# Will this change to a Trainium2 kernel pass its check?

The kernel runs 3 model parts in a row (retnet, t5enc, opt) on the 8 cores of one Trainium2 chip. It is written with Tile and Bass and kept as a source tree under src/, which a build step joins into one file. The check builds it, runs it in the instruction-level simulator with the race detector on, and compares the outputs with a reference. The source before the change passes.

## The change

~~~diff
--- a/src/common/gather.py
+++ b/src/common/gather.py
@@ -5,5 +5,6 @@
     out, slot = flat.rearrange("p (r f) -> p r f", r=CORES), env.exchange.slot()
     count = env.exchange.gather(out, mine.rearrange("p k t -> p (k t)"), slot)
     env.exchange.arrived(slot, count, out)
+    env.stream.yield_to(env.hidden[chunk.home])
     return Gathered(flat.rearrange("p (r k t) -> p r k t", r=CORES, k=KT), chunk)
 
--- a/src/common/loom.py
+++ b/src/common/loom.py
@@ -26,6 +26,9 @@
         for stage in stages:
             for us in stage:
                 self.step(us)
+    def some(self, stage, steps):
+        for _ in range(steps):
+            self.step(next(stage))
     def braid(self, *shares):
         live = [[0.0, total, stage] for stage, total in shares]
         while live:
--- a/src/common/stream.py
+++ b/src/common/stream.py
@@ -27,6 +27,7 @@
 class Stream:
     def __init__(self, env, loads):
         self.env, self.waiting, self.live, self.head, self.count = env, list(loads), [], 0, 0
+        self.behind = None
         self.lanes = [env.tc.alloc_semaphore(f"weights{i}") for i in range(LANES)]
     def room(self, need):
         if not self.live:
@@ -46,10 +47,17 @@
             self.issue(load)
             self.live.append(load)
     def issue(self, load):
-        lane = self.lanes[self.count % LANES]
+        nc, lane, tiles = self.env.nc, self.lanes[self.count % LANES], [load.tile]
         self.count += 1
-        with self.env.tc.tile_critical(name="weights", done={(lane, DONE): [load.tile]}):
-            self.env.nc.sync.dma_start(out=load.tile, in_=load.view()).then_inc(lane, DONE)
+        if self.behind is not None:
+            tiles.append(self.behind)
+        with self.env.tc.tile_critical(name="weights", done={(lane, DONE): tiles}):
+            if self.behind is not None:
+                nc.sync.keepalive_nop([nc.sync.lower_ap(self.behind)])
+            nc.sync.dma_start(out=load.tile, in_=load.view()).then_inc(lane, DONE)
+        self.behind = None
+    def yield_to(self, tile):
+        self.behind = tile
     def free(self, load):
         load.freed = True
         while self.live and self.live[0].freed:
--- a/src/common/vectors.py
+++ b/src/common/vectors.py
@@ -1,8 +1,8 @@
 from src.common.kinds import BF16, F32, P
 GROUPS = (
     ("retnet_g_a", 1, 16), ("retnet_g_m", 1, 16), ("t5enc_g_a", 1, 16), ("t5enc_g_m", 1, 16),
-    ("opt_g_a", 2, 16), ("opt_b_a", 2, 16),
-    ("opt_g_m", 2, 16), ("opt_b_m", 2, 16), ("opt_b_o", 2, 16), ("opt_b_down", 2, 16),
+    (None, 4, 16),
+    ("opt_g_a", 2, 16), ("opt_b_a", 2, 16), ("opt_g_m", 2, 16), ("opt_b_m", 2, 16), ("opt_b_o", 2, 16), ("opt_b_down", 2, 16),
     ("opt_b_up", 2, 8), ("opt_b_q", 2, 2), ("opt_b_k", 2, 2), ("opt_b_v", 2, 2),
 )
 class Vectors:
@@ -19,7 +19,7 @@
         nc.vector.memset(rows_in, 0.0)
         for name, layers, rows in GROUPS:
             first = self.where[name][0] - b * P
-            if 0 <= first < P:
+            if name and 0 <= first < P:
                 src = env.ins[name]
                 src = src.rearrange("l (m p) -> (l m) p", p=P) if layers > 1 else src.rearrange("(m p) -> m p", p=P)
                 nc.scalar.dma_start(out=rows_in[first : first + layers * rows, :], in_=src)
@@ -28,6 +28,10 @@
         turned = self.env.arena.bank(self.bank, [P, P], BF16)
         self.env.nc.tensor.transpose(turned, rows_in, self.env.const.identity)
         self.env.nc.vector.tensor_copy(self.cols[:, b * P : (b + 1) * P], turned)
+    def later(self, b):
+        rows_in = self.load(b)
+        yield 12.0
+        self.turn(b, rows_in)
     def get(self, name, layer=0):
         first, rows = self.where[name]
         return self.cols[:, first + layer * rows : first + (layer + 1) * rows]
--- a/src/retnet/ingest.py
+++ b/src/retnet/ingest.py
@@ -40,6 +40,7 @@
     for j in range(chunk.tiles):
         src = env.ins["retnet_x"][chunk.tile_cols(j), :].rearrange("(r t) f -> r t f", r=CORES)
         nc.gpsimd.dma_start(out=rows[j * GRAIN : (j + 1) * GRAIN, :], in_=src[bass.ds(pid, 1), :, :].rearrange("r t f -> (r t) f"))
+    yield 8.0
     turned = arena.bank(bank, [P, KT, chunk.own], BF16)
     for k in range(KT):
         nc.tensor.transpose(turned[:, k, :], rows[:, k * P : (k + 1) * P], env.const.identity[: chunk.own, : chunk.own])
--- a/src/retnet/layer.py
+++ b/src/retnet/layer.py
@@ -5,29 +5,28 @@
 from src.common.project_out import partial_sums
 from src.common.residual import streams
 from src.common.settle import to_hidden, to_layer
-from src.retnet import ingest, mlp, project, tables
+from src.retnet import ingest, mlp, project
 from src.retnet.config import CHUNKS, EPS
 from src.retnet.plan import VT, Buffers, Weights
 from src.retnet.retention import Retention
+from src.retnet.tables import Tables
 NORM_BANK, STAT_BANK, OUT_BANK = 7, 6, 6
 class Retnet:
     def __init__(self, env, weights):
         self.env, self.w, self.bufs = env, weights, Buffers(env)
         self.evac, self.x = Evac(env.nc), streams(env, CHUNKS)
-        self.turn = Banks(env.arena, (4, 5, 6))
+        self.turn, self.tables = Banks(env.arena, (4, 5, 6)), Tables(env, self.bufs)
         self.hidden, self.attention = [None, None], [None, None]
         self.first, self.second = [None, None], [None, None]
     def gain(self, name):
         return self.env.vectors.get(name)
-    def tables(self):
-        tables.rotation(self.env, self.bufs, self.turn)
-        tables.decay(self.env, self.bufs)
+    def own_stream(self):
+        for c in CHUNKS:
+            yield from ingest.own_rows(self.env, c, self.x[c.index], 7)
     def load_rows(self, c):
         return ingest.load_rows(self.env, c)
     def ingest(self, c, rows):
         self.hidden[c.index] = yield from ingest.normed(self.env, c, rows, self.gain("retnet_g_a"), self.turn, self.evac)
-    def own_rows(self, c):
-        return ingest.own_rows(self.env, c, self.x[c.index], 7)
     def project(self, c, part):
         h, banks, last = self.hidden[c.index], self.env.banks, c is CHUNKS[-1]
         if part in ("q", "k"):
--- a/src/retnet/tables.py
+++ b/src/retnet/tables.py
@@ -1,25 +1,30 @@
 from src.common.kinds import ACT, ALU, BF16, F32, I32, P
 from src.retnet.config import KEY_SCALE, TOKENS
-def rotation(env, bufs, banks):
-    nc = env.nc
-    for i, (name, out) in enumerate((("retnet_cos", bufs.cos), ("retnet_sin", bufs.sin))):
-        rows = env.arena.sbuf("att", [P, TOKENS // P, P], BF16, bufs.temp + i * 1536)
-        nc.scalar.dma_start(out=rows, in_=env.ins[name].rearrange("(n p) c -> p n c", p=P))
-        turned = banks.take([P, TOKENS], BF16)
-        for n in range(TOKENS // P):
-            nc.tensor.transpose(turned[:, n * P : (n + 1) * P], rows[:, n, :], env.const.identity)
-        nc.vector.tensor_copy(out, turned)
-def decay(env, bufs):
-    nc = env.nc
-    gap = env.arena.sbuf("att", [P, TOKENS], I32, bufs.temp)
-    nc.gpsimd.iota(gap, pattern=[[1, TOKENS]], base=0, channel_multiplier=-1)
-    wide = env.arena.sbuf("att", [P, TOKENS], F32, bufs.temp + 4 * TOKENS)
-    nc.vector.tensor_scalar(wide, gap, 0, None, op0=ALU.max)
-    rate = env.arena.sbuf("att", [P, 1], BF16, bufs.temp + 8 * TOKENS)
-    nc.scalar.dma_start(out=rate, in_=env.ins["retnet_log_decay"][:].partition_broadcast(P))
-    rate32 = env.arena.sbuf("att", [P, 1], F32, bufs.temp + 8 * TOKENS + 32)
-    nc.vector.tensor_copy(rate32, rate)
-    nc.scalar.activation(wide, wide, ACT.Exp, scale=rate32)
-    nc.vector.tensor_scalar(wide, wide, KEY_SCALE, None, op0=ALU.mult)
-    nc.gpsimd.affine_select(bufs.fade, wide, pattern=[[1, TOKENS]], compare_op=ALU.is_ge, fill=0.0, base=0, channel_multiplier=-1)
+class Tables:
+    def __init__(self, env, bufs):
+        self.env, self.bufs = env, bufs
+        tile = lambda shape, dtype, at: env.arena.sbuf("att", shape, dtype, bufs.temp + at)
+        self.rows = [tile([P, TOKENS // P, P], BF16, i * 1536) for i in range(2)]
+        self.gap, self.wide = tile([P, TOKENS], I32, 3072), tile([P, TOKENS], F32, 3072 + 4 * TOKENS)
+        self.rate, self.rate32 = tile([P, 1], BF16, 9216), tile([P, 1], F32, 9248)
+    def load(self):
+        nc, ins = self.env.nc, self.env.ins
+        for rows, name in zip(self.rows, ("retnet_cos", "retnet_sin")):
+            nc.scalar.dma_start(out=rows, in_=ins[name].rearrange("(n p) c -> p n c", p=P))
+        nc.scalar.dma_start(out=self.rate, in_=ins["retnet_log_decay"][:].partition_broadcast(P))
+        nc.gpsimd.iota(self.gap, pattern=[[1, TOKENS]], base=0, channel_multiplier=-1)
+    def rotation(self, banks):
+        nc = self.env.nc
+        for rows, out in zip(self.rows, (self.bufs.cos, self.bufs.sin)):
+            turned = banks.take([P, TOKENS], BF16)
+            for n in range(TOKENS // P):
+                nc.tensor.transpose(turned[:, n * P : (n + 1) * P], rows[:, n, :], self.env.const.identity)
+            nc.vector.tensor_copy(out, turned)
+    def decay(self):
+        nc, wide = self.env.nc, self.wide
+        nc.vector.tensor_scalar(wide, self.gap, 0, None, op0=ALU.max)
+        nc.vector.tensor_copy(self.rate32, self.rate)
+        nc.scalar.activation(wide, wide, ACT.Exp, scale=self.rate32)
+        nc.vector.tensor_scalar(wide, wide, KEY_SCALE, None, op0=ALU.mult)
+        nc.gpsimd.affine_select(self.bufs.fade, wide, pattern=[[1, TOKENS]], compare_op=ALU.is_ge, fill=0.0, base=0, channel_multiplier=-1)
 
--- a/src/schedule.py
+++ b/src/schedule.py
@@ -39,36 +39,35 @@
     ret = Retnet(env, weights[0])
     env.stream = Stream(env, [x for w in weights for x in w.loads])
     rows = [ret.load_rows(a)]
+    gains = vectors.load(0)
+    ret.tables.load()
     env.stream.pump(1)
     rows.append(ret.load_rows(b))
     env.stream.pump()
-    first = vectors.load(0)
-    vectors.turn(0, first)
+    vectors.turn(0, gains)
     loom.run(ret.ingest(a, rows[0]))
-    ret.tables()
+    ret.tables.rotation(ret.turn)
     loom.braid((ret.project(a, "q"), 6.3), (ret.ingest(b, rows[1]), 3.2))
-    loom.run(ret.project(a, "k"), ret.project(a, "v"), ret.project(a, "gate"))
     env.pid = env.nc.gpsimd.partition_id()
-    for c in LONG:
-        ret.own_rows(c)
-    for i in (1, 2):
-        vectors.turn(i, vectors.load(i))
-    loom.run(ret.scores(a), ret.project(b, "q"), ret.mix(a))
+    loom.spawn(ret.own_stream())
+    loom.run(ret.project(a, "k"))
+    ret.tables.decay()
+    loom.run(ret.project(a, "v"), ret.project(a, "gate"), ret.scores(a), ret.project(b, "q"), ret.mix(a))
     norm = loom.spawn(ret.head_norm(a))
-    loom.run(ret.project(b, "k"))
+    loom.run(ret.project(b, "k"), ret.project(b, "v"))
     loom.join(norm)
     loom.run(ret.project_out(a))
     to_a = loom.spawn(ret.settle(a))
-    loom.run(ret.project(b, "v"), ret.project(b, "gate"), ret.scores(b))
+    for i in (1, 2):
+        loom.spawn(vectors.later(i))
+    loom.run(ret.project(b, "gate"), ret.scores(b), ret.mix(b))
+    norm = loom.spawn(ret.head_norm(b))
     up = ret.up(a, loom.join(to_a))
-    loom.step(next(up))
-    loom.run(ret.mix(b))
-    norm = loom.spawn(ret.head_norm(b))
-    loom.run(up)
+    loom.some(up, 3)
     loom.join(norm)
     loom.run(ret.project_out(b))
     to_b = loom.spawn(ret.settle(b))
-    loom.run(ret.down(a))
+    loom.run(up, ret.down(a))
     done_a = loom.spawn(ret.finish(a))
     loom.run(ret.up(b, loom.join(to_b)), ret.down(b))
     done_b = loom.spawn(ret.finish(b))
@@ -85,28 +84,50 @@
     for part in "kv":
         loom.run(t5.project(b, hid, part, env.banks))
     loom.braid((t5.attend(a), 20), (t5.project(b, hid, "q", side), 6.3))
-    loom.run(t5.project_out(a, side))
+    attend = t5.attend(b)
+    out = t5.project_out(a, side)
+    for _ in range(8):
+        loom.some(out, 2)
+        loom.some(attend, 1)
     to_a = loom.spawn(t5.settle(a))
-    loom.run(t5.attend(b), t5.project_out(b, side))
+    loom.run(out, attend, t5.project_out(b, side))
     to_b = loom.spawn(t5.settle(b))
     loom.run(t5.gated(a, loom.join(to_a), env.banks), t5.down(a, env.banks))
     done_a = loom.spawn(t5.finish(a))
-    loom.run(t5.gated(b, loom.join(to_b), env.banks), t5.down(b, env.banks))
-    done_b = loom.spawn(t5.finish(b))
-    hidden = loom.join(done_a)
+    loom.run(t5.gated(b, loom.join(to_b), env.banks))
+    opt_layers(env, weights[1:], t5, done_a)
+def opt_layers(env, weights, t5, done):
+    loom = env.loom
+    a, b = SHORT
+    hidden = loom.join(done)
     bufs = opt_plan.Buffers(env)
-    for i in range(2):
-        hidden = opt_layer(env, Opt(env, i, weights[1 + i], t5.opt_x, bufs), hidden)
+    filler = t5.down(LONG[1], env.banks)
+    first, second = (Opt(env, i, weights[i], t5.opt_x, bufs) for i in range(2))
+    for part in "kvq":
+        loom.run(first.project(a, hidden[0], part))
+    loom.braid((first.attend(a), 8), (all_parts(first, b, hidden[1]), 6.3))
+    loom.run(first.project_out(a))
+    to_a = loom.spawn(first.settle(a))
+    loom.braid((first.attend(b), 4), (take(filler, 5), 5))
+    loom.run(first.project_out(b))
+    to_b = loom.spawn(first.settle(b))
+    loom.run(filler)
+    loom.spawn(t5.finish(LONG[1]))
+    hidden = mlp(loom, first, (to_a, to_b))
+    tasks = []
+    for c in SHORT:
+        loom.run(all_parts(second, c, loom.join(hidden[c.index])), second.attend(c), second.project_out(c))
+        tasks.append(loom.spawn(second.settle(c)))
+    mlp(loom, second, tasks)
     while loom.tasks:
         loom.join(loom.tasks[0])
-def opt_layer(env, opt, hidden):
-    loom, tasks = env.loom, []
-    for c in SHORT:
-        h = hidden[c.index] if not hasattr(hidden[c.index], "gen") else loom.join(hidden[c.index])
-        for part in "kvq":
-            loom.run(opt.project(c, h, part))
-        loom.run(opt.attend(c), opt.project_out(c))
-        tasks.append(loom.spawn(opt.settle(c)))
+def all_parts(opt, c, hidden):
+    for part in "kvq":
+        yield from opt.project(c, hidden, part)
+def take(stage, steps):
+    for _ in range(steps):
+        yield next(stage)
+def mlp(loom, opt, tasks):
     out = []
     for c in SHORT:
         loom.run(opt.up(c, loom.join(tasks[c.index])), opt.down(c))
~~~

## Review

The change moves stages in src/schedule.py, adds yields and a shared waiting tile for weight loads. Question: what does src/schedule.py look like up to line 80 before the change, and which engines and banks does it hand out?

~~~text
$ cat -n src/schedule.py | sed -n '1,80p'
1	from contextlib import ExitStack
2	from src.common.arena import Arena, Banks
3	from src.common.boundary import SendRing
4	from src.common.consts import Consts
5	from src.common.env import Env
6	from src.common.exchange import Exchange
7	from src.common.kinds import BF16, CORES, ENGINES, KT, MODEL, P
8	from src.common.loom import Loom
9	from src.common.settle import Turn
10	from src.common.stream import Stream
11	from src.common.tokens import LONG, SHORT
12	from src.common.vectors import Vectors
13	from src.opt import plan as opt_plan
14	from src.opt.layer import Opt
15	from src.retnet import plan as retnet_plan
16	from src.retnet.layer import Retnet
17	from src.t5enc import plan as t5enc_plan
18	from src.t5enc.layer import T5enc
19	def run(tc, ins, outs):
20	    with ExitStack() as stack:
21	        arena = Arena(stack.enter_context(tc.sbuf_pool(name="arena", bufs=1)), stack.enter_context(tc.psum_pool(name="banks", bufs=1)))
22	        env = Env(tc, ins, outs, arena)
23	        flat = lambda name: arena.sbuf(name, [P, CORES * KT * 48], BF16)
24	        env.hidden, env.recv = [flat(f"hidden{c}") for c in range(2)], [flat(f"recv{c}") for c in range(2)]
25	        chunks = (LONG, LONG, SHORT)
26	        env.landing = [[env.nc.dram_tensor(f"rows{i}_{c.index}", [c.width, MODEL], BF16)[:, :] for c in chunks[i]] for i in range(3)]
27	        receives = [*env.hidden, *env.recv, *(t for pair in env.landing for t in pair)]
28	        env.exchange = stack.enter_context(Exchange(tc, receives, slots=80))
29	        stack.enter_context(tc.manual_schedule(engines=ENGINES))
30	        env.loom, env.turn, env.sends = Loom(), Turn(), SendRing(arena)
31	        env.banks = Banks(arena, (0, 1, 2, 3))
32	        program(env)
33	def program(env):
34	    loom = env.loom
35	    weights = [retnet_plan.Weights(env.ins), t5enc_plan.Weights(env.ins), *(opt_plan.Weights(env.ins, i) for i in range(2))]
36	    a, b = LONG
37	    env.const = Consts(env)
38	    env.vectors = vectors = Vectors(env, bank=7)
39	    ret = Retnet(env, weights[0])
40	    env.stream = Stream(env, [x for w in weights for x in w.loads])
41	    rows = [ret.load_rows(a)]
42	    env.stream.pump(1)
43	    rows.append(ret.load_rows(b))
44	    env.stream.pump()
45	    first = vectors.load(0)
46	    vectors.turn(0, first)
47	    loom.run(ret.ingest(a, rows[0]))
48	    ret.tables()
49	    loom.braid((ret.project(a, "q"), 6.3), (ret.ingest(b, rows[1]), 3.2))
50	    loom.run(ret.project(a, "k"), ret.project(a, "v"), ret.project(a, "gate"))
51	    env.pid = env.nc.gpsimd.partition_id()
52	    for c in LONG:
53	        ret.own_rows(c)
54	    for i in (1, 2):
55	        vectors.turn(i, vectors.load(i))
56	    loom.run(ret.scores(a), ret.project(b, "q"), ret.mix(a))
57	    norm = loom.spawn(ret.head_norm(a))
58	    loom.run(ret.project(b, "k"))
59	    loom.join(norm)
60	    loom.run(ret.project_out(a))
61	    to_a = loom.spawn(ret.settle(a))
62	    loom.run(ret.project(b, "v"), ret.project(b, "gate"), ret.scores(b))
63	    up = ret.up(a, loom.join(to_a))
64	    loom.step(next(up))
65	    loom.run(ret.mix(b))
66	    norm = loom.spawn(ret.head_norm(b))
67	    loom.run(up)
68	    loom.join(norm)
69	    loom.run(ret.project_out(b))
70	    to_b = loom.spawn(ret.settle(b))
71	    loom.run(ret.down(a))
72	    done_a = loom.spawn(ret.finish(a))
73	    loom.run(ret.up(b, loom.join(to_b)), ret.down(b))
74	    done_b = loom.spawn(ret.finish(b))
75	    t5enc_then_opt(env, weights[1:], ret.x, done_a, done_b)
76	def t5enc_then_opt(env, weights, x, done_a, done_b):
77	    loom = env.loom
78	    a, b = LONG
79	    t5 = T5enc(env, weights[0], x)
80	    side = Banks(env.arena, (6, 7))
~~~

The change inserts a blank group in the vector table and defers blocks 1 and 2. Question: how does src/common/vectors.py lay out the blocks, how many blocks exist, and does the constructor accept a name of None?

~~~text
$ cat -n src/common/vectors.py | sed -n '1,50p'
1	from src.common.kinds import BF16, F32, P
2	GROUPS = (
3	    ("retnet_g_a", 1, 16), ("retnet_g_m", 1, 16), ("t5enc_g_a", 1, 16), ("t5enc_g_m", 1, 16),
4	    ("opt_g_a", 2, 16), ("opt_b_a", 2, 16),
5	    ("opt_g_m", 2, 16), ("opt_b_m", 2, 16), ("opt_b_o", 2, 16), ("opt_b_down", 2, 16),
6	    ("opt_b_up", 2, 8), ("opt_b_q", 2, 2), ("opt_b_k", 2, 2), ("opt_b_v", 2, 2),
7	)
8	class Vectors:
9	    def __init__(self, env, bank):
10	        self.env, self.bank, self.where, row = env, bank, {}, 0
11	        for name, layers, rows in GROUPS:
12	            self.where[name] = (row, rows)
13	            row += layers * rows
14	        self.blocks = -(-row // P)
15	        self.cols = env.const.carve.tile([P, self.blocks * P], F32)
16	    def load(self, b):
17	        nc, env = self.env.nc, self.env
18	        rows_in = env.const.carve.tile([P, P], BF16)
19	        nc.vector.memset(rows_in, 0.0)
20	        for name, layers, rows in GROUPS:
21	            first = self.where[name][0] - b * P
22	            if 0 <= first < P:
23	                src = env.ins[name]
24	                src = src.rearrange("l (m p) -> (l m) p", p=P) if layers > 1 else src.rearrange("(m p) -> m p", p=P)
25	                nc.scalar.dma_start(out=rows_in[first : first + layers * rows, :], in_=src)
26	        return rows_in
27	    def turn(self, b, rows_in):
28	        turned = self.env.arena.bank(self.bank, [P, P], BF16)
29	        self.env.nc.tensor.transpose(turned, rows_in, self.env.const.identity)
30	        self.env.nc.vector.tensor_copy(self.cols[:, b * P : (b + 1) * P], turned)
31	    def get(self, name, layer=0):
32	        first, rows = self.where[name]
33	        return self.cols[:, first + layer * rows : first + (layer + 1) * rows]
~~~

vectors.py showed 348 rows and so 3 blocks after the change. The Tables class places its tiles at bufs.temp plus 0 to 9252 in region att. Question: what is temp in src/retnet/plan.py, which buffers lie above it, and in which order are the weights loaded?

~~~text
$ cat -n src/retnet/plan.py | sed -n '1,26p'
1	from src.common.arena import Carve
2	from src.common.kinds import BF16, F32, P
3	from src.common.stream import Panels
4	from src.retnet.config import CHUNKS, TOKENS, VALUE
5	VT, TILES = VALUE // P, TOKENS // P
6	class Weights:
7	    def __init__(self, ins):
8	        get = lambda w, width: Panels(ins[f"retnet_{w}"][:, :], width)
9	        self.q, self.k, self.v, self.gate = (get(w, 256) for w in ("w_q", "w_k", "w_v", "w_g"))
10	        self.o, self.up, self.down = get("w_o", 512), get("w_up", 256), get("w_down", 512)
11	        self.loads = [x for w in (self.q, self.k, self.v, self.gate, self.o, self.up, self.down) for x in w.loads]
12	class Buffers:
13	    def __init__(self, env):
14	        act = Carve(env.arena, "act")
15	        pair = lambda: [act.tile([P, TOKENS], BF16) for _ in range(2)]
16	        self.q, self.k = pair(), pair()
17	        self.v = act.tile([P, TILES, VALUE], BF16)
18	        self.gate = act.tile([P, VT, TOKENS], BF16)
19	        self.mix = [act.tile([P, VT, c.width], BF16) for c in CHUNKS]
20	        self.hid = [act.tile([P, VT, c.width], BF16) for c in CHUNKS]
21	        att = Carve(env.arena, "att")
22	        self.cos, self.sin = att.tile([P, TOKENS], BF16), att.tile([P, TOKENS], BF16)
23	        self.fade = att.tile([P, TOKENS], F32)
24	        self.temp = att.at
25	        self.rows = att.at + 10496
26	        self.squares = self.temp
~~~

The decay table is now built after project(a, k). Question: does src/retnet/project.py read fade, cos or sin, or write into the bytes above bufs.temp, before the decay step?

~~~text
$ cat -n src/retnet/project.py | sed -n '1,49p'
1	from src.common.kinds import ACT, ALU, F32, KT, P
2	from src.common.loom import pe_us
3	from src.common.mm import chain
4	from src.common.tokens import natural_order
5	from src.retnet.config import VALUE
6	def rotated(env, panels, hidden, out, bufs, banks, last):
7	    nc, arena, chunk = env.nc, env.arena, hidden.chunk
8	    panel, raw = panels.loads[0], []
9	    for half in range(2):
10	        bank = banks.take([P, chunk.width], F32)
11	        chain(nc, natural_order(bank, chunk.tiles), [(panel.tile[:, k, half::2], hidden.natural(k)) for k in range(KT)])
12	        raw.append(bank)
13	        if half == 0:
14	            yield pe_us(KT, chunk.width)
15	    if last:
16	        env.stream.free(panel)
17	    cos, sin = bufs.cos[:, chunk.cols], bufs.sin[:, chunk.cols]
18	    temp = [arena.sbuf("att", [P, chunk.width], F32, bufs.temp + i * 1536) for i in range(4)]
19	    nc.vector.tensor_tensor(temp[0], raw[0], cos, ALU.mult)
20	    nc.vector.tensor_tensor(temp[1], raw[1], sin, ALU.mult)
21	    nc.gpsimd.tensor_tensor(out[0][:, chunk.cols], temp[0], temp[1], ALU.subtract)
22	    nc.vector.tensor_tensor(temp[2], raw[1], cos, ALU.mult)
23	    nc.vector.tensor_tensor(temp[3], raw[0], sin, ALU.mult)
24	    nc.gpsimd.tensor_tensor(out[1][:, chunk.cols], temp[2], temp[3], ALU.add)
25	    yield pe_us(KT, chunk.width)
26	def values(env, panels, hidden, bufs, banks, last):
27	    nc, chunk = env.nc, hidden.chunk
28	    half = VALUE // 2
29	    for j in range(chunk.tiles):
30	        n = chunk.first_tile + j
31	        bank = banks.take([P, VALUE], F32)
32	        for side in range(2):
33	            chain(nc, bank[:, side * half : (side + 1) * half], [(hidden.block(k, j), panels.loads[side].tile[:, k, :]) for k in range(KT)])
34	            if last and j == chunk.tiles - 1:
35	                env.stream.free(panels.loads[side])
36	            yield pe_us(KT, half)
37	        stat = env.arena.sbuf("att", [P, 2], F32, bufs.temp + 6144 + n * 32)
38	        wide = env.arena.sbuf("att", [P, VALUE], F32, bufs.temp + 6400 + n % 2 * 2048)
39	        nc.scalar.activation(wide, bank, ACT.Copy, accum_out=stat[:, 0:1])
40	        nc.vector.tensor_scalar(stat[:, 1:2], stat[:, 0:1], 1.0 / VALUE, None, op0=ALU.mult)
41	        nc.gpsimd.tensor_scalar(bufs.v[:, n, :], wide, stat[:, 1:2], None, op0=ALU.subtract)
42	def gates(env, panels, hidden, bufs, banks, last):
43	    nc, chunk = env.nc, hidden.chunk
44	    for m in range(VALUE // P):
45	        bank = banks.take([P, chunk.width], F32)
46	        chain(nc, natural_order(bank, chunk.tiles), [(panels.column(k, m), hidden.natural(k)) for k in range(KT)])
47	        env.stream.used(panels, m, last)
48	        nc.scalar.activation(bufs.gate[:, m, chunk.cols], bank, ACT.Silu)
49	        yield pe_us(KT, chunk.width)
~~~

src/retnet/project.py line 18 puts four tiles at bufs.temp plus 0, 1536, 3072 and 4608, while the changed Tables keeps gap at bufs.temp plus 3072 until decay. Question: how does the documentation describe tiles that share bytes by offset and their release?

~~~text
$ grep -rnE 'offset=|overlap|stale|released' docs
(library or docs, not printed)
~~~

The widths of the overlapping tiles depend on the chunk. Question: what are width, tiles and first_tile for LONG and SHORT in src/common/tokens.py?

~~~text
$ cat -n src/common/tokens.py | sed -n '1,19p'
1	from src.common.kinds import CORES, KT, P
2	GRAIN = P // CORES
3	class Chunk:
4	    def __init__(self, index, first_tile, tiles, home, at=0):
5	        self.index, self.first_tile, self.tiles, self.home, self.at = index, first_tile, tiles, home, at
6	        self.first, self.width, self.own = first_tile * P, tiles * P, tiles * GRAIN
7	    def buffer(self, homes):
8	        return homes[self.home][:, self.at : self.at + KT * self.width]
9	    @property
10	    def cols(self):
11	        return slice(self.first, self.first + self.width)
12	    def tile_cols(self, j):
13	        return slice(self.first + j * P, self.first + (j + 1) * P)
14	LONG = (Chunk(0, 0, 3, 0), Chunk(1, 3, 3, 1))
15	SHORT = (Chunk(0, 0, 2, 0), Chunk(1, 2, 1, 0, 2 * P * KT))
16	def owner_order(ap, tiles):
17	    return ap.rearrange("p (s j t) -> p j s t", s=CORES, j=tiles)
18	def natural_order(ap, tiles):
19	    return ap.rearrange("p (j s t) -> p j s t", s=CORES, j=tiles)
~~~

The sizes of several att tiles are stated in TOKENS, others in VALUE or the chunk's width. Question: what values have TOKENS, VALUE and CHUNKS in src/retnet/config.py?

~~~text
$ cat -n src/retnet/config.py | sed -n '1,8p'
1	from src.common.tokens import LONG
2	CHUNKS = LONG
3	TOKENS = 768
4	KEY = 256
5	VALUE = 512
6	HIDDEN = 512
7	EPS, HEAD_EPS = 1e-6, 1e-5
8	KEY_SCALE = 0.0625
~~~

LONG is 384 columns wide, so temp[2] and temp[3] cover bytes 3072 to 6144 above bufs.temp, exactly those of gap. The grep pointed to docs/trainium-docs/programming-models/02-tile.md lines 48 and 50. Question: what happens when an overwritten tile is read later?

~~~text
$ cat -n docs/trainium-docs/programming-models/02-tile.md | sed -n '20,75p'
(library or docs, not printed)
~~~

Boundaries of LONG and SHORT chunks are now open together. Question: how does SendRing in src/common/boundary.py share the 15360 bytes of send?

~~~text
$ cat -n src/common/boundary.py | sed -n '1,49p'
1	from src.common.kinds import ALU, BF16, CORES, F32, KT, P
2	SEND_BYTES = 15360
3	FLIGHT_US = 4.0
4	class SendRing:
5	    def __init__(self, arena):
6	        self.arena, self.at = arena, 0
7	    def take(self, per, own):
8	        need = CORES * per * own * 2
9	        if self.at + need > SEND_BYTES:
10	            self.at = 0
11	        tile = self.arena.sbuf("send", [P, CORES, per, own], BF16, self.at)
12	        self.at += need
13	        return tile
14	class Boundary:
15	    def __init__(self, env, chunk, groups):
16	        self.env, self.chunk, self.groups, self.per = env, chunk, groups, KT // groups
17	        self.size = self.per * chunk.own
18	        whole, step = chunk.buffer(env.recv), CORES * self.size
19	        self.recv = [whole[:, g * step : (g + 1) * step].rearrange("p (r f) -> p r f", r=CORES) for g in range(groups)]
20	        self.slots = [env.exchange.slot() for _ in range(groups)]
21	        self.counts, self.sent = [0] * groups, [None] * groups
22	    def buffer(self):
23	        return self.env.sends.take(self.per, self.chunk.own)
24	    def send(self, g, tile):
25	        self.counts[g] = self.env.exchange.scatter(self.recv[g], tile.rearrange("p s i t -> p s (i t)"), self.slots[g])
26	        self.sent[g] = self.env.loom.clock
27	    def rows(self, g):
28	        return slice(g * self.per, (g + 1) * self.per)
29	    def add_to(self, x, bias, after):
30	        for g in range(self.groups):
31	            while self.sent[g] is None:
32	                yield 0.2
33	            yield max(0.0, self.sent[g] + FLIGHT_US - self.env.loom.clock)
34	            self.add_group(g, x, bias)
35	            if after:
36	                after(self.rows(g))
37	            yield 0.3
38	    def add_group(self, g, x, bias):
39	        nc, own, recv = self.env.nc, self.chunk.own, self.recv[g]
40	        self.env.exchange.arrived(self.slots[g], self.counts[g], recv)
41	        part = self.env.arena.sbuf("norm", [P, 4, self.size], F32, 0)
42	        nc.vector.tensor_tensor(part, recv[:, 0:4, :], recv[:, 4:8, :], ALU.add)
43	        nc.vector.tensor_tensor(part[:, 0:2, :], part[:, 0:2, :], part[:, 2:4, :], ALU.add)
44	        nc.vector.tensor_tensor(part[:, 0, :], part[:, 0, :], part[:, 1, :], ALU.add)
45	        mine = x[:, self.rows(g), :]
46	        nc.vector.tensor_tensor(mine, mine, part[:, 0, :].rearrange("p (k t) -> p k t", t=own), ALU.add)
47	        if bias is not None:
48	            cols = bias[:, self.rows(g)].unsqueeze(2).broadcast_to([P, self.per, own])
49	            nc.vector.tensor_tensor(mine, mine, cols, ALU.add)
~~~

02-tile.md line 48 showed that an overlapping tile's first write waits for the last use of the earlier one. Temp[2] is written on vector before gap is read on vector. Question: where does the documentation define the engine order under manual_schedule?

~~~text
$ grep -rnE manual_schedule docs/trainium-docs/programming-models/02-tile.md
(library or docs, not printed)
~~~

The new loom.some calls can run a generator out. Question: how many times does partial_sums in src/common/project_out.py yield, against the 16 steps now taken?

~~~text
$ cat -n src/common/project_out.py | sed -n '1,16p'
1	from src.common.kinds import CORES, F32, P
2	from src.common.loom import pe_us
3	from src.common.mm import chain
4	def partial_sums(env, panels, acts, boundary, banks, evac, last):
5	    nc, chunk = env.nc, boundary.chunk
6	    for g in range(boundary.groups):
7	        out = boundary.buffer()
8	        for i in range(boundary.per):
9	            m = g * boundary.per + i
10	            bank = banks.take([P, chunk.width], F32)
11	            chain(nc, bank, [(panels.column(k, m), acts[k]) for k in range(len(acts))])
12	            evac.copy(out[:, :, i, :], bank.rearrange("p (s t) -> p s t", s=CORES))
13	            env.stream.used(panels, m, last)
14	            if i == boundary.per - 1:
15	                boundary.send(g, out)
16	            yield pe_us(len(acts), chunk.width)
~~~

partial_sums yields KT times, so 16 single steps need KT of at least 16; 02-tile.md line 184 says listed engines keep the written order. Question: does ENGINES in src/common/kinds.py include the vector engine, and what is KT?

~~~text
$ cat -n src/common/kinds.py | sed -n '1,13p'
1	from concourse import mybir
2	BF16, F32, I32 = mybir.dt.bfloat16, mybir.dt.float32, mybir.dt.int32
3	ACT = mybir.ActivationFunctionType
4	ALU = mybir.AluOpType
5	AXIS_X, AXIS_XY = mybir.AxisListType.X, mybir.AxisListType.XY
6	ENGINE = mybir.EngineType
7	ENGINES = {ENGINE.PE, ENGINE.Activation, ENGINE.DVE, ENGINE.Pool, ENGINE.SP}
8	P = 128
9	CORES = 8
10	MODEL = 2048
11	KT = MODEL // P
12	def size_of(dtype):
13	    return mybir.dt.size(dtype)
~~~

src/common/kinds.py line 7 lists DVE in ENGINES, and KT is 2048/128 = 16. The deciding order is on DVE: temp[2] is written before gap is read, on shared bytes.

## Verdict

1. Tables keeps gap at bufs.temp + 3072, 4*768 = 3072 bytes long, so bytes 3072 to 6144. Load writes gap by iota on gpsimd; decay, which reads it on vector, now follows project(a, "q") and project(a, "k").
2. Before, tables() wrote and read gap and wide together, ahead of every project stage.
3. rotated (project.py line 18) puts temp[i] at bufs.temp + 1536*i, 384*4 = 1536 bytes each. Temp[2] (3072 to 4608) and temp[3] (4608 to 6144) cover gap, and vector writes both in project(a, "q").
4. 02-tile.md line 48: a tile's first write waits for the last use of tiles written earlier on its bytes. That use is decay's tensor_scalar on vector. ENGINES holds DVE and line 184 keeps the written order, so the write of temp[2] waits for an instruction behind it on its own queue. This is the weightiest risk: the build likely reports a deadlock.
5. Closed: wide (6144 to 9216) and rate (9216) lie above temp; rotation reads rows before project(a, "q"). Vectors: 64 + 64 + 192 + 28 = 348 rows, 3 blocks, no group crossing a block. project_out yields 16 times, as 8*2 steps take.
6. Open, weighed lower: bank 7 of own_rows and vectors.later; the sync wait on hidden tiles.

Forecast: deadlock.

## The check

~~~text
tile_stack_retnet_t5enc_opt.py: 43 modules, 1382 lines
E   concourse.bass_interp.DeadlockException: Deadlock detected!
E   Tile t129_813 (needed by I-8913, InstRemoteWaitInc from src/common/stream.py:54) is waiting for a slot of tag 't129' (without tag= or offset=, a tile's tag is its name) of pool 'arena' (bufs=1); live tiles on the bytes of that tag's free slots: t36_162.
E   Tile t94_463 (needed by I-464, InstMatmult from src/retnet/ingest.py:33) is waiting for a slot of tag 't94' (without tag= or offset=, a tile's tag is its name) of pool 'banks' (bufs=1); live tiles on the bytes of that tag's free slots: t91_448.
E   Tile t89_440 (needed by I-445, InstTensorTensor from src/retnet/project.py:22) is waiting for a slot of tag 't89' (without tag= or offset=, a tile's tag is its name) of pool 'arena' (bufs=1); live tiles on the bytes of that tag's free slots: t28_142.
E   If tiles on the same bytes must be live at the same time, give one of them other bytes, for example with offset= or a larger ring window.
Core 0 deadlocked waiting for tile slot t129_813 (space=SB, bytes=1048576, tag=Some("t129_arena_95")) in I-8913
Core 0 deadlocked waiting for tile slot t94_463 (space=PSUM, bytes=262144, tag=Some("t94_banks_98")) in I-464
Core 0 deadlocked waiting for tile slot t89_440 (space=SB, bytes=196608, tag=Some("t89_arena_95")) in I-445
(cores stuck: [0]; every core's waits and its program are in check.log)
1 failed
~~~

## Finding the cause

The check reported a build deadlock and names t28, t36 and t91 as live tiles under t89, t129 and t94. Question: does check.log tie t28 to src/retnet/tables.py?

~~~text
$ grep -rnE 't28_142|tables\.py|t91_448|t36_162' check.log
93:Core 0, ins I-533, InstTensorScalarPtr from src/retnet/tables.py:25 deadlocked waiting for instruction I-531, InstTensorTensor from src/retnet/project.py:23 to start in instruction I-533
94:Core 0, ins I-534, InstTensorCopy from src/retnet/tables.py:26 deadlocked waiting for instruction I-533, InstTensorScalarPtr from src/retnet/tables.py:25 to start in instruction I-534
95:Core 0, ins I-535, InstActivation from src/retnet/tables.py:27 deadlocked waiting for instruction I-533, InstTensorScalarPtr from src/retnet/tables.py:25 to complete in instruction I-535
96:Core 0, ins I-535, InstActivation from src/retnet/tables.py:27 deadlocked waiting for instruction I-534, InstTensorCopy from src/retnet/tables.py:26 to complete in instruction I-535
97:Core 0, ins I-535, InstActivation from src/retnet/tables.py:27 deadlocked waiting for instruction I-477, InstActivation from src/common/mm.py:19 to start in instruction I-535
98:Core 0, ins I-536, InstTensorScalarPtr from src/retnet/tables.py:28 deadlocked waiting for instruction I-535, InstActivation from src/retnet/tables.py:27 to complete in instruction I-536
99:Core 0, ins I-536, InstTensorScalarPtr from src/retnet/tables.py:28 deadlocked waiting for instruction I-534, InstTensorCopy from src/retnet/tables.py:26 to start in instruction I-536
100:Core 0, ins I-537, InstTensorScalarAffineSelect from src/retnet/tables.py:29 deadlocked waiting for instruction I-536, InstTensorScalarPtr from src/retnet/tables.py:28 to complete in instruction I-537
101:Core 0, ins I-537, InstTensorScalarAffineSelect from src/retnet/tables.py:29 deadlocked waiting for instruction I-532, InstTensorTensor from src/retnet/project.py:24 to start in instruction I-537
151:Core 0, ins I-573, InstActivation from src/retnet/project.py:39 deadlocked waiting for instruction I-535, InstActivation from src/retnet/tables.py:27 to start in instruction I-573
152:Core 0, ins I-573, InstActivation from src/retnet/project.py:39 deadlocked waiting for instruction I-533, InstTensorScalarPtr from src/retnet/tables.py:25 to start in instruction I-573
154:Core 0, ins I-574, InstTensorScalarPtr from src/retnet/project.py:40 deadlocked waiting for instruction I-536, InstTensorScalarPtr from src/retnet/tables.py:28 to start in instruction I-574
157:Core 0, ins I-575, InstTensorScalarPtr from src/retnet/project.py:41 deadlocked waiting for instruction I-537, InstTensorScalarAffineSelect from src/retnet/tables.py:29 to start in instruction I-575
403:Core 0, ins I-633, InstActivation from src/retnet/project.py:39 deadlocked waiting for instruction I-534, InstTensorCopy from src/retnet/tables.py:26 to start in instruction I-633
404:Core 0, ins I-633, InstActivation from src/retnet/project.py:39 deadlocked waiting for instruction I-533, InstTensorScalarPtr from src/retnet/tables.py:25 to start in instruction I-633
[cut]
~~~

t89 is needed at project.py line 22, the write of temp[2]. A new home for gap must be free from load until decay. Question: does the changed src/retnet/tables.py leave bytes from 9280 above bufs.temp unused?

~~~text
$ cat -n src/retnet/tables.py | sed -n '1,30p'
1	from src.common.kinds import ACT, ALU, BF16, F32, I32, P
2	from src.retnet.config import KEY_SCALE, TOKENS
3	class Tables:
4	    def __init__(self, env, bufs):
5	        self.env, self.bufs = env, bufs
6	        tile = lambda shape, dtype, at: env.arena.sbuf("att", shape, dtype, bufs.temp + at)
7	        self.rows = [tile([P, TOKENS // P, P], BF16, i * 1536) for i in range(2)]
8	        self.gap, self.wide = tile([P, TOKENS], I32, 3072), tile([P, TOKENS], F32, 3072 + 4 * TOKENS)
9	        self.rate, self.rate32 = tile([P, 1], BF16, 9216), tile([P, 1], F32, 9248)
10	    def load(self):
11	        nc, ins = self.env.nc, self.env.ins
12	        for rows, name in zip(self.rows, ("retnet_cos", "retnet_sin")):
13	            nc.scalar.dma_start(out=rows, in_=ins[name].rearrange("(n p) c -> p n c", p=P))
14	        nc.scalar.dma_start(out=self.rate, in_=ins["retnet_log_decay"][:].partition_broadcast(P))
15	        nc.gpsimd.iota(self.gap, pattern=[[1, TOKENS]], base=0, channel_multiplier=-1)
16	    def rotation(self, banks):
17	        nc = self.env.nc
18	        for rows, out in zip(self.rows, (self.bufs.cos, self.bufs.sin)):
19	            turned = banks.take([P, TOKENS], BF16)
20	            for n in range(TOKENS // P):
21	                nc.tensor.transpose(turned[:, n * P : (n + 1) * P], rows[:, n, :], self.env.const.identity)
22	            nc.vector.tensor_copy(out, turned)
23	    def decay(self):
24	        nc, wide = self.env.nc, self.wide
25	        nc.vector.tensor_scalar(wide, self.gap, 0, None, op0=ALU.max)
26	        nc.vector.tensor_copy(self.rate32, self.rate)
27	        nc.scalar.activation(wide, wide, ACT.Exp, scale=self.rate32)
28	        nc.vector.tensor_scalar(wide, wide, KEY_SCALE, None, op0=ALU.mult)
29	        nc.gpsimd.affine_select(self.bufs.fade, wide, pattern=[[1, TOKENS]], compare_op=ALU.is_ge, fill=0.0, base=0, channel_multiplier=-1)
~~~

A place for gap must avoid other att tiles that are live before decay. Question: which lines of src/ place tiles in the att region?

~~~text
$ grep -rnE '"att"|bufs\.(temp|rows|squares)' src
src/retnet/tables.py:6:        tile = lambda shape, dtype, at: env.arena.sbuf("att", shape, dtype, bufs.temp + at)
src/retnet/project.py:18:    temp = [arena.sbuf("att", [P, chunk.width], F32, bufs.temp + i * 1536) for i in range(4)]
src/retnet/project.py:37:        stat = env.arena.sbuf("att", [P, 2], F32, bufs.temp + 6144 + n * 32)
src/retnet/project.py:38:        wide = env.arena.sbuf("att", [P, VALUE], F32, bufs.temp + 6400 + n % 2 * 2048)
src/retnet/plan.py:21:        att = Carve(env.arena, "att")
src/retnet/retention.py:19:            faded = self.env.arena.sbuf("att", [P, chunk.width], BF16, bufs.rows + r * 768)
src/retnet/retention.py:26:        self.square = arena.sbuf("att", [P, VT, chunk.width], BF16, bufs.squares)
src/common/arena.py:12:    ("att", 21504),
src/common/attention.py:16:        return self.env.arena.sbuf("att", shape, dtype, self.at + at)
src/t5enc/plan.py:21:        att = Carve(env.arena, "att")
~~~

Check.log line 93 ties the read of gap, tables.py line 25, to a wait behind project.py line 23. tables.py leaves bytes from 9280 on unused, but values and retention tiles reach them after decay. Question: does the check pass once gap lies there?

The message names tile t89, needed by project.py line 22, the first write of temp[2] at bufs.temp + 3072, waiting for live tile t28, which is likely gap. Tables puts gap on bytes 3072 to 6144 above bufs.temp, the bytes of temp[2] and temp[3]. The iota fills it in load; its last use is tables.py line 25 in decay, which the change moved behind project(a, "q") and project(a, "k"). Vector keeps the written order (check.log line 93: tables.py:25 waits for project.py:23), so line 22 waits for a release that comes behind it. The waits of t94 and t129 likely follow from it. The move of decay behind the project stages set it off; gap's old place, bytes 0 to 3072, lies under temp[0] and temp[1] as well.

~~~diff
--- a/src/retnet/tables.py
+++ b/src/retnet/tables.py
@@ -5,7 +5,7 @@
         self.env, self.bufs = env, bufs
         tile = lambda shape, dtype, at: env.arena.sbuf("att", shape, dtype, bufs.temp + at)
         self.rows = [tile([P, TOKENS // P, P], BF16, i * 1536) for i in range(2)]
-        self.gap, self.wide = tile([P, TOKENS], I32, 3072), tile([P, TOKENS], F32, 3072 + 4 * TOKENS)
+        self.gap, self.wide = tile([P, TOKENS], I32, 9280), tile([P, TOKENS], F32, 3072 + 4 * TOKENS)
         self.rate, self.rate32 = tile([P, 1], BF16, 9216), tile([P, 1], F32, 9248)
     def load(self):
         nc, ins = self.env.nc, self.env.ins
~~~

Gap then lies on bytes 9280 to 12352 above bufs.temp, inside att, and the tiles of values and scores that reach those bytes are written after decay. The cycle goes away and the build likely goes through.

~~~text
tile_stack_retnet_t5enc_opt.py: 43 modules, 1382 lines
Relative error of output 0 in the simulator: 5.062e-03
Relative error of output 1 in the simulator: 6.643e-03
Relative error of output 2 in the simulator: 8.049e-03
1 passed
~~~

## Why

In the version that failed, src/retnet/tables.py kept gap on bytes 3072 to 6144 above bufs.temp, the bytes of temp[2] and temp[3] in src/retnet/project.py line 18. The iota in load fills gap, but decay, its reader, came after project(a, "q"). So the first write of temp[2] (line 22) waited for gap's last use (tables.py line 25), written later on the same vector engine, and the build ended in a deadlock. Moving gap alone to offset 9280 made the check pass, which bears this out.

In these runs, the version that failed wrote temp[2] on gap's bytes ahead of gap's last read in vector's order; the original placed that read before any projection, and the version that passed gave gap bytes that the temp tiles do not reach.

Read before the verdict: src/schedule.py:1-80, src/common/vectors.py:1-50, src/retnet/plan.py:1-26, src/retnet/project.py:1-49, src/common/tokens.py:1-19, src/retnet/config.py:1-8, docs/trainium-docs/programming-models/02-tile.md:20-75, src/common/boundary.py:1-49, src/common/project_out.py:1-16, src/common/kinds.py:1-13.
